# Will this change to a Trainium2 kernel pass its check?

The kernel runs 3 model parts in a row (electra, cnx2, lstm) on the 8 cores of one Trainium2 chip. It is written with Tile and Bass and kept as a source tree under src/, which a build step joins into one file. The check builds it, runs it in the instruction-level simulator with the race detector on, and compares the outputs with a reference. The source before the change passes.

## The change

~~~diff
--- a/src/common/stream.py
+++ b/src/common/stream.py
@@ -34,9 +34,9 @@
             while at < len(loads) and (k == len(groups) - 1 or sum(size(out) for _, out, _ in loads[first : at + 1]) <= total):
                 at += 1
             self.groups[key] = (loads[first:at], limit)
-    def advance(self, key):
+    def advance(self, key, after=None):
         self.vectors(self.vectors_later.pop(key, ()))
         loads, limit = self.groups.pop(key, ((), 0))
         if loads:
-            self.load(loads, self.env.tile(key)[:], limit)
+            self.load(loads, self.env.tile(key)[:] if after is None else after, limit)
 
--- a/src/loads.py
+++ b/src/loads.py
@@ -8,7 +8,14 @@
     env.stream.vectors(small + c_load.vector_loads(env))
     env.stream.vectors_later = {"e_got_a": ll["small"]}
     env.stream.load(now)
-    rest = c_load.loads(env, 0) + c_load.loads(env, 1) + ll["in"] + ll["back"] + ll["out"] + ll["up"] + ll["down"]
+    rest = c_load.loads(env, 0) + c_load.loads(env, 1) + ll["in"] + ll["back"]
     sizes = {"e_got_a": 3.1, "c_edges": 0.9, "c_hall_0_2": 0.6, "c_sizes_0": 0.7, "c_got_0_2": 1.4, "c_hall_1_2": 0.9, "c_sizes_1": 0.75}
-    env.stream.plan({key: (mb * 1e6, LIMIT) for key, mb in sizes.items()} | {"l_xin_2": (0, 300_000)}, rest)
+    env.stream.plan({key: (mb * 1e6, LIMIT) for key, mb in sizes.items()} | {"l_xin_2": (0, LIMIT)}, rest)
+    tail = ll["out"] + ll["up"] + ll["down"]
+    counts = {"state 0": 5, "state 1": 4, "state 2": 2, "state 3": 2, "state 4": 2, "state 5": 2, "state 6": 2, "state 7": 2, "state 8": 1}
+    at = 0
+    for key, n in counts.items():
+        env.stream.groups[key] = (tail[at : at + n], LIMIT)
+        at += n
+    assert at == len(tail), (at, len(tail))
 
--- a/src/lstm/chain.py
+++ b/src/lstm/chain.py
@@ -21,6 +21,7 @@
     ps = recur.drive(env, 0)
     for i in range(STEPS):
         recur.step(env, i, ps)
+        env.stream.advance(f"state {i}", env.tile("l_trail")[:, i])
         side.go("unpack", 1)
         if i + 1 < STEPS:
             ps = recur.drive(env, i + 1)
~~~

## Review

The diff takes the loads of out, up and down off the end of the planned list and puts them into nine groups released by advance with keys state 0 to state 8. What does the whole stream class do with a group, its limit and the release operand that the hunk in src/common/stream.py now takes from the caller?

~~~text
$ cat -n src/common/stream.py | sed -n '1,60p'
1	RING = 12
2	LIMIT = 4_000_000
3	def size(ap):
4	    n = 2
5	    for d in ap.shape:
6	        n *= d
7	    return n
8	class Stream:
9	    def __init__(self, env):
10	        self.env, self.groups, self.vectors_later = env, {}, {}
11	        self.rings = [[env.tc.alloc_semaphore(f"stream_{k}_{n}") for n in range(RING)] for k in range(2)]
12	        self.turn = 0
13	    def load(self, loads, after=None, limit=LIMIT):
14	        nc, ring = self.env.nc, self.rings[self.turn % 2]
15	        self.turn += 1
16	        if after is not None:
17	            nc.sync.keepalive_nop([nc.sync.lower_ap(after)])
18	        sizes = [size(out) for _, out, _ in loads]
19	        done, over = {}, 0
20	        with self.env.tc.tile_critical(name=f"stream_{self.turn}", done=done):
21	            for n, (name, out, in_) in enumerate(loads):
22	                while over < n and (sum(sizes[over : n + 1]) > limit or n - over >= RING):
23	                    nc.sync.wait_ge(ring[over % RING], 16 * (over // RING + 1))
24	                    over += 1
25	                nc.sync.dma_start(out=out, in_=in_).then_inc(ring[n % RING], 16)
26	                done.setdefault((ring[n % RING], 16 * (n // RING + 1)), []).append(self.env.tile(name)[:])
27	    def vectors(self, loads):
28	        for _, out, in_ in loads:
29	            self.env.nc.gpsimd.dma_start(out=out, in_=in_)
30	    def plan(self, groups, loads):
31	        at = 0
32	        for k, (key, (total, limit)) in enumerate(groups.items()):
33	            first = at
34	            while at < len(loads) and (k == len(groups) - 1 or sum(size(out) for _, out, _ in loads[first : at + 1]) <= total):
35	                at += 1
36	            self.groups[key] = (loads[first:at], limit)
37	    def advance(self, key):
38	        self.vectors(self.vectors_later.pop(key, ()))
39	        loads, limit = self.groups.pop(key, ((), 0))
40	        if loads:
41	            self.load(loads, self.env.tile(key)[:], limit)
~~~

Stream.load at lines 13 to 26 places a keepalive_nop for the release on nc.sync, then DMA starts on one of two alternating semaphore rings, with counts that restart at 16 in each group. From the hunk in src/lstm/chain.py: what runs around the new advance?

~~~text
$ cat -n src/lstm/chain.py | sed -n '1,60p'
1	from src.cnx2 import emit
2	from src.common.env import ACT
3	from src.common.warm import warm
4	from src.electra import emit as e_emit
5	from src.electra.config import SECOND
6	from src.lstm import project, recur, tail
7	from src.lstm.config import CHUNKS, STEPS
8	EMITS = ("cnx2 emit", "electra emit a", "electra emit b")
9	def run(env):
10	    side, projection = env.side, project.Projection(env)
11	    side.finish("electra b")
12	    env.nc.scalar.preload_act_table(ACT.Sigmoid)
13	    side.finish("lstm prepare")
14	    side.add("cnx2 emit", emit.emit(env))
15	    side.add("electra emit b", e_emit.emit(env, SECOND))
16	    side.add("unpack", emit.unpack(env))
17	    warm(env, 4)
18	    side.go("unpack")
19	    env.stream.advance("l_xin_2")
20	    names = [f"tail {c}" for c in range(len(CHUNKS))]
21	    ps = recur.drive(env, 0)
22	    for i in range(STEPS):
23	        recur.step(env, i, ps)
24	        side.go("unpack", 1)
25	        if i + 1 < STEPS:
26	            ps = recur.drive(env, i + 1)
27	        if i > 0:
28	            projection.step(i - 1)
29	            for c, (first, steps) in enumerate(CHUNKS):
30	                if first + steps == i:
31	                    side.add(names[c], tail.tail(env, c, projection.ps))
32	        side.share(EMITS, 3 if i < 4 else 1)
33	        warm(env, 1 if any(n in side.stages for n in names) else 6)
34	        for name in names:
35	            side.window(name, 2)
36	    warm(env, 6)
37	    projection.step(STEPS - 1)
38	    side.finish(*EMITS)
39	    side.add(names[-1], tail.tail(env, len(CHUNKS) - 1, projection.ps))
40	    side.race(names[-1])
~~~

Lines 13 to 26 of src/common/stream.py reuse a ring every second group. From the diff: where are the advance calls, the l_trail and l_xin_2 tiles, and the tail loads ll with out, up and down set up in src?

~~~text
$ grep -rnE 'stream\.|l_trail|l_xin|"(out|up|down|back)"|STEPS =|tile_critical|l_up|l_down|l_out' src
src/electra/chain.py:33:    env.stream.advance("e_got_a")
src/electra/chain.py:51:    env.stream.advance("c_edges")
src/electra/output.py:13:    ps = env.arena.bank(part.banks["out"], [128, K, n], name="out")
src/electra/mlp.py:12:    ps = env.arena.turn(part.banks["up"], [128, GROUP, n], name="up")
src/electra/mlp.py:26:    ps, last = env.arena.bank(part.banks["down"], [128, K, n], name="down"), (KH - 1, K - 1)
src/cnx2/down.py:6:    mlp, w = t("mlp"), t("down")
src/cnx2/down.py:10:        banks = [env.arena.turn(BANKS["down"], [128, n], name="down") for _ in piece]
src/cnx2/chain.py:9:    ("down", 0): ([("electra b", 2), ("cnx2 diagonals 1", 3)], 1),
src/cnx2/chain.py:12:    ("down", 1): ([("electra b", 2)], 1),
src/cnx2/chain.py:35:        env.stream.advance(f"c_hall_{b}_2")
src/cnx2/chain.py:43:        env.stream.advance(f"c_sizes_{b}")
src/cnx2/chain.py:47:        env.stream.advance(f"c_got_{b}_2")
src/cnx2/chain.py:50:            fill(env, "down", 0)
src/cnx2/chain.py:54:            fill(env, "down", 1)
src/cnx2/config.py:16:BANKS = {"prepare": (5, 6), "piece": (0, 1, 2), "sums": (3, 4), "up": (0, 1, 2), "total": 3, "down": (0, 1, 2, 3, 4)}
src/cnx2/plan.py:14:    conv, up, down, fold = (f"c_{stage}_{b}" for stage in ("conv", "up", "down", "fold"))
src/cnx2/plan.py:42:STAGES = ["c_window", *(f"c_{s}_{b}" for b in "01" for s in ("conv", "up", "down", "fold")), "c_emit"]
src/cnx2/up.py:12:    w, mlp, size = t("up"), t("mlp"), t("size")
src/cnx2/up.py:13:    ps = [env.arena.turn(BANKS["up"], [128, 8, OWN], name="up") for _ in range(HT)]
src/cnx2/emit.py:6:    env.exchange.gather(env.tile(f"l_xin_{p}")[:], env.tile("c_y")[:, at, :], "R p k c -> S p R k c")
src/cnx2/emit.py:11:            env.nc.vector.tensor_copy(x[:, piece[0] : piece[-1] + 1, r, :], env.tile(f"l_xin_{p}")[:, r])
src/rounds.py:7:THIRD_ROUND = ["l_xin_0", "l_xin_1", "l_xin_2", "l_trail", *(f"l_{t}_{i}" for i in range(len(CHUNKS)) for t in ("all_stats", "hin", "hall"))]
src/common/stream.py:20:        with self.env.tc.tile_critical(name=f"stream_{self.turn}", done=done):
src/common/pipeline.py:49:        with self.env.tc.tile_critical(name=f"{self.name}_{name}", done=done):
src/lstm/recur.py:7:    out = env.tile("l_trail")[:, i].rearrange("p q b s -> p q (b s)")
src/lstm/recur.py:21:    nc, trail, back = env.nc, env.tile("l_trail"), env.tile("l_back")
src/lstm/chain.py:19:    env.stream.advance("l_xin_2")
src/lstm/config.py:22:BANKS = {"prepare": (5, 6), "gates": (0, 1), "proj": (2, 3), "flip": (4,), "up": (5,), "down": (6, 6, 0, 1)}
src/lstm/mlp.py:9:    ps = env.arena.turn(BANKS["up"], [128, n], name="lup")
src/lstm/mlp.py:11:        nc.tensor.matmul(ps[:], lhsT=env.tile("l_up")[:, kt, m * 128 : (m + 1) * 128], rhs=t("hin")[:, kt, :], start=kt == 0, stop=kt == KT - 1)
src/lstm/mlp.py:21:    ps = env.arena.bank(BANKS["down"][i], [n, OWN], name="ldown")
src/lstm/mlp.py:25:            nc.tensor.matmul(ps[:], lhsT=t("hall")[:, r, m, :], rhs=env.tile("l_down")[:, HT * r + m, :], start=False, stop=(m, r) == (HT - 1, 7))
src/lstm/project.py:16:            nc.tensor.matmul(out, lhsT=env.tile("l_trail")[:, i + 1, q, b, :], rhs=env.tile("l_wo")[:, kt, :], start=False, stop=kt == KT - 1)
src/lstm/plan.py:7:    **{f"l_xin_{p}": ([128, 8, 2, 48], BF16, "c_fold_1", "l_recur") for p in range(3)},
src/lstm/plan.py:15:    "l_up": ([128, KT, MINE], BF16, "c_load", "l_tail"),
src/lstm/plan.py:16:    "l_down": ([128, 8 * HT, OWN], BF16, "c_load", "l_tail"),
src/lstm/plan.py:24:    "l_trail": ([128, STEPS + 1, 8, 2, SEQ], BF16, "c_fold_1", "l_tail"),
src/lstm/load.py:27:    up = by_unit("l_up", t("l_up")[:], i["w_mup"][:, :])
src/lstm/load.py:29:    down = [("l_down", t("l_down")[:, k : k + 4], wide[:, k : k + 4]) for k in range(0, 24, 4)]
src/lstm/load.py:30:    return {"in": w_in, "small": small, "back": back, "out": out, "up": up, "down": down}
(45 lines in all)
~~~

The new advance stands between recur.step and side.go in lines 22 to 24 of src/lstm/chain.py, and src/lstm/recur.py lines 7 and 21 name l_trail; src/lstm/plan.py line 24 gives it STEPS + 1 columns. Which engine or exchange writes column i in src/lstm/recur.py, and is column i or i + 1 the new state?

~~~text
$ cat -n src/lstm/recur.py | sed -n '1,60p'
1	from src.common.env import ACT, ALU
2	from src.lstm.config import BANKS, GATES, GROUPS, KT, SEQ, WIDE, XK, slot
3	def share_first(env):
4	    env.nc.vector.transpose(env.tile("l_hT")[:, 0, :], env.tile("l_h")[:])
5	    send(env, 0)
6	def send(env, i):
7	    out = env.tile("l_trail")[:, i].rearrange("p q b s -> p q (b s)")
8	    env.exchange.gather(out, env.tile("l_hT")[:, i % 2, :], "R (q u) c -> S (R u) q c", sizes={"u": 16}, key=f"state {i}")
9	def spots(ps):
10	    return [(ps[SEQ * j : SEQ * (j + 1)], slice(WIDE * j, WIDE * (j + 1))) for j in range(GROUPS)]
11	def drive(env, i):
12	    nc, x, w_in, b_in = env.nc, env.tile("l_x"), env.tile("l_in"), env.tile("l_bin")
13	    ps = env.arena.turn(BANKS["gates"], [128, GATES, WIDE], name="gates")
14	    for out, cols in spots(ps):
15	        nc.tensor.matmul(out, lhsT=env.tile("ones")[0:1, :SEQ], rhs=b_in[:, :, cols], start=True, stop=False)
16	    for k in range(XK):
17	        for out, cols in spots(ps):
18	            nc.tensor.matmul(out, lhsT=x[:, k, i * SEQ : (i + 1) * SEQ], rhs=w_in[:, k, :, cols], start=False, stop=False)
19	    return ps
20	def step(env, i, ps):
21	    nc, trail, back = env.nc, env.tile("l_trail"), env.tile("l_back")
22	    for kt in range(KT):
23	        q, b = slot(kt)
24	        for out, cols in spots(ps):
25	            mm = nc.tensor.matmul(out, lhsT=trail[:, i, q, b, :], rhs=back[:, kt, :, cols], start=False, stop=kt == KT - 1)
26	            env.exchange.read_early(mm, f"state {i}")
27	    act, gc, tmp, h, hT = (env.tile(f"l_{n}") for n in ("act", "gc", "tmp", "h", "hT"))
28	    nc.scalar.activation(act[:, 0:2], ps[:, 0:2], ACT.Sigmoid)
29	    nc.scalar.activation(gc[:, 0], ps[:, 2], ACT.Tanh)
30	    nc.scalar.activation(act[:, 2], ps[:, 3], ACT.Sigmoid)
31	    nc.vector.tensor_tensor(tmp[:, 0:2], act[:, 0:2], gc[:], ALU.mult)
32	    nc.vector.tensor_tensor(gc[:, 1], tmp[:, 0], tmp[:, 1], ALU.add)
33	    nc.scalar.activation(tmp[:, 2], gc[:, 1], ACT.Tanh)
34	    nc.vector.tensor_tensor(h[:, :WIDE], act[:, 2], tmp[:, 2], ALU.mult)
35	    nc.vector.transpose(hT[:, (i + 1) % 2, :], h[:])
36	    send(env, i + 1)
~~~

The grep pointed to src/lstm/load.py lines 27 to 30 for the tail loads. What are the numbers of the loads out, up and down that the counts in src/loads.py split over the states, and do they sum to the count of the diff?

~~~text
$ cat -n src/lstm/load.py | sed -n '1,32p'
1	import concourse.bass as bass
2	from src.common import vectors
3	from src.common.env import ALU
4	from src.lstm.config import BANKS, D, GATES, GROUPS, KT, OWN, SEQ, SLIM, WIDE, XK
5	from src.lstm.plan import HID
6	def mine(env, weight, gate=0):
7	    return weight[:, bass.ds(env.ranks["sync"] * OWN + gate * D, OWN)]
8	def by_unit(name, tile, weight):
9	    rows = weight.rearrange("(r k u) c -> r u k c", r=8, k=KT)
10	    return [(name, tile[SLIM * r : SLIM * (r + 1)], rows[r]) for r in range(8)]
11	def loads(env):
12	    i = {n.removeprefix("lstm_"): v for n, v in env.ins.items() if n.startswith("lstm_")}
13	    t, at = env.tile, bass.ds(env.ranks["gpsimd"] * OWN, OWN)
14	    w_in = []
15	    for g in range(GATES):
16	        for name, lo in (("l_in", 0), ("l_in2", 768)):
17	            w_in.append((name, t(name)[:, :, g, :], mine(env, i["w_in"][lo : lo + 768, :], g).rearrange("(k p) c -> p k c", p=128)))
18	    small = [("l_bin", t("l_bin")[:], i["b_in"][:].rearrange("(g c) -> g c", c=D).unsqueeze(0)[:, :, at])]
19	    for name, source in (("l_h", "h0"), ("l_c0", "c0")):
20	        for j in range(GROUPS):
21	            small.append((name, t(name)[j * SEQ : (j + 1) * SEQ, :WIDE], i[source][:, j * WIDE : (j + 1) * WIDE]))
22	    small += vectors.loads(env, "l_hid", HID)
23	    small += [(a, t(a)[:], i[b][:].unsqueeze(0)) for a, b in (("l_bo", "b_o"), ("l_bdown", "b_mdown"))]
24	    small += [(a, t(a)[:], i[b][:].unsqueeze(0).broadcast_to([128, OWN])) for a, b in (("l_g", "g_m"), ("l_b", "b_m"))]
25	    back = [load for g in range(GATES) for load in by_unit("l_back", t("l_back")[:, :, g, :], mine(env, i["w_back"][:, :], g))]
26	    out = by_unit("l_wo", t("l_wo")[:], i["w_o"][:, :])
27	    up = by_unit("l_up", t("l_up")[:], i["w_mup"][:, :])
28	    wide = i["w_mdown"][:, :].rearrange("(k p) c -> p k c", p=128)
29	    down = [("l_down", t("l_down")[:, k : k + 4], wide[:, k : k + 4]) for k in range(0, 24, 4)]
30	    return {"in": w_in, "small": small, "back": back, "out": out, "up": up, "down": down}
31	def clear_pads(env):
32	    env.nc.gpsimd.memset(env.tile("l_h")[:, WIDE:], 0.0)
~~~

The grep pointed to src/lstm/mlp.py lines 11 and 25 as readers of l_up and l_down. How do these lines stand relative to one another, and do they start or wait for any DMA on nc.sync that the new groups could now stand before or behind?

~~~text
$ cat -n src/lstm/mlp.py | sed -n '1,40p'
1	from src.common.env import ACT
2	from src.common.vectors import column
3	from src.lstm.config import BANKS, CHUNKS, HT, KT, OWN, SEQ
4	from src.lstm.norm import tiles
5	from src.lstm.plan import HID
6	from src.lstm.project import bias_row
7	def up(env, i, m):
8	    nc, t, n = env.nc, tiles(env, i), CHUNKS[i][1] * SEQ
9	    ps = env.arena.turn(BANKS["up"], [128, n], name="lup")
10	    for kt in range(KT):
11	        nc.tensor.matmul(ps[:], lhsT=env.tile("l_up")[:, kt, m * 128 : (m + 1) * 128], rhs=t("hin")[:, kt, :], start=kt == 0, stop=kt == KT - 1)
12	    nc.scalar.activation(t("hid")[:, m, :], ps[:], ACT.Relu, bias=column(env, "l_hid", HID, "lstm_b_mup")[:, m : m + 1])
13	def share(env, i, m):
14	    t, n = tiles(env, i), CHUNKS[i][1] * SEQ
15	    if n > 32:
16	        env.exchange.gather(t("hall")[:, :, m, :], t("hid")[:, m, :], "R p n -> S p R n")
17	    elif m == HT - 1:
18	        env.exchange.gather(t("hall")[:], t("hid")[:], "R p m n -> S p R m n")
19	def down(env, i):
20	    nc, t, n = env.nc, tiles(env, i), CHUNKS[i][1] * SEQ
21	    ps = env.arena.bank(BANKS["down"][i], [n, OWN], name="ldown")
22	    bias_row(env, ps[:], n, env.tile("l_bdown")[:])
23	    for m in range(HT):
24	        for r in range(8):
25	            nc.tensor.matmul(ps[:], lhsT=t("hall")[:, r, m, :], rhs=env.tile("l_down")[:, HT * r + m, :], start=False, stop=(m, r) == (HT - 1, 7))
26	        if m < HT - 1:
27	            yield None
28	    yield ps
~~~

Lines 25 to 30 of src/lstm/load.py give 8 loads of l_wo, 8 of l_up and 6 of l_down, 22 as the counts; l_up ends in state 5, l_down in state 8. Hazards: readers emitted before those loads, ring reuse, the exchange wait behind l_trail. src/lstm/chain.py uses CHUNKS, STEPS and side: where are they set, and gather and read_early?

~~~text
$ grep -rnE '^(CHUNKS|STEPS|SLIM|KT|SEQ|HT|OWN|MINE|.*CHUNKS.*=)|def (go|window|share|race|finish|add|gather|read_early|tail|tile)\(|read_early|"l_(wo|back)"|nc\.sync' src
src/electra/load.py:10:    queues = (nc.sync, nc.scalar, nc.sync, nc.scalar, nc.sync)
src/electra/load.py:14:    nc.sync.dma_start(out=t("e_wqk")[:, :, 64:128], in_=i["w_k"][:, :].rearrange("(k p) c -> p k c", p=128))
src/electra/load.py:17:    nc.sync.dma_start(out=t("e_bqk")[0:64, :], in_=i["b_q"][:].unsqueeze(1))
src/electra/load.py:18:    nc.sync.dma_start(out=t("e_bqk")[64:128, :], in_=i["b_k"][:].unsqueeze(1))
src/electra/load.py:19:    nc.sync.dma_start(out=t("e_bv")[:], in_=i["b_v"][:].unsqueeze(0))
src/cnx2/config.py:3:OWN, HALO = 48, 3
src/cnx2/config.py:6:HT = 3
src/cnx2/config.py:7:MINE = HT * 128
src/cnx2/window.py:8:def window(env):
src/cnx2/conv.py:15:def share(env, b, norm):
src/cnx2/fold.py:11:        env.exchange.read_early(mm, got.tensor.name)
src/cnx2/up.py:19:                env.exchange.read_early(mm, h.tensor.name)
src/schedule.py:33:        env.ranks = {"sync": nc.sync.partition_id(), "vector": nc.vector.partition_id(), "gpsimd": nc.gpsimd.partition_id()}
src/common/arena.py:35:    def tile(self, name):
src/common/stream.py:17:            nc.sync.keepalive_nop([nc.sync.lower_ap(after)])
src/common/stream.py:23:                    nc.sync.wait_ge(ring[over % RING], 16 * (over // RING + 1))
src/common/stream.py:25:                nc.sync.dma_start(out=out, in_=in_).then_inc(ring[n % RING], 16)
src/common/weave.py:8:    def add(self, name, stage):
src/common/weave.py:16:    def go(self, name, quanta=1):
src/common/weave.py:21:    def window(self, name, quanta):
src/common/weave.py:25:    def finish(self, *names):
src/common/weave.py:29:    def share(self, names, quanta):
src/common/weave.py:34:    def race(self, first):
src/common/env.py:25:    def tile(self, name):
src/common/exchange.py:23:    def read_early(self, reader, key):
src/common/exchange.py:26:    def gather(self, out, in_, pattern, landing=None, **how):
src/common/exchange.py:43:                nc.sync.dma_start(out=out, in_=landing)
src/common/norms.py:31:    def tile(self, what):
src/common/norms.py:33:    def add(self, tiles):
src/lstm/recur.py:21:    nc, trail, back = env.nc, env.tile("l_trail"), env.tile("l_back")
src/lstm/recur.py:26:            env.exchange.read_early(mm, f"state {i}")
src/lstm/config.py:3:KT = 12
src/lstm/config.py:6:HT = MINE // 128
src/lstm/config.py:21:CHUNKS = ((0, 4), (4, 4), (8, 3), (11, 1))
src/lstm/tail.py:6:def tail(env, i, ps):
src/lstm/mlp.py:13:def share(env, i, m):
src/lstm/project.py:9:        first, steps = next(c for c in CHUNKS if c[0] <= i < sum(c))
src/lstm/project.py:16:            nc.tensor.matmul(out, lhsT=env.tile("l_trail")[:, i + 1, q, b, :], rhs=env.tile("l_wo")[:, kt, :], start=False, stop=kt == KT - 1)
src/lstm/plan.py:11:    "l_back": ([128, KT, GATES, OWN], BF16, "c_load", "l_recur"),
src/lstm/plan.py:13:    "l_wo": ([128, KT, OWN], BF16, "c_load", "l_tail"),
(42 lines in all)
~~~

CHUNKS in src/lstm/config.py line 21 sum to 4 + 4 + 3 + 1 = 12 steps, and chunk 0 is (0, 4), so line 31 of src/lstm/chain.py adds tail 0 at i = 4; src/common/exchange.py lines 23 and 26 hold read_early and gather. From the grep, src/lstm/tail.py line 6 defines tail: in which quantum does it emit up and down?

~~~text
$ cat -n src/lstm/tail.py | sed -n '1,40p'
1	from src.common.env import ALU
2	from src.common.weave import AWAY
3	from src.lstm import mlp
4	from src.lstm.config import CHUNKS, HT, OWN, SEQ
5	from src.lstm.norm import normalize, share_statistics, tiles
6	def tail(env, i, ps):
7	    nc, t, (first, steps) = env.nc, tiles(env, i), CHUNKS[i]
8	    rows = slice(first * SEQ, (first + steps) * SEQ)
9	    nc.vector.tensor_tensor(t("z")[:], ps[:], t("res")[:], ALU.add)
10	    share_statistics(env, i)
11	    yield AWAY
12	    normalize(env, i)
13	    yield AWAY
14	    for m in range(HT):
15	        mlp.up(env, i, m)
16	        mlp.share(env, i, m)
17	        yield
18	    for ys in mlp.down(env, i):
19	        if ys is None:
20	            yield
21	    nc.vector.tensor_tensor(t("y")[:], ys[:], t("z")[:], ALU.add)
22	    every = env.dram["y2"]
23	    env.exchange.collect(every[rows, :], lambda r: every[rows, r * OWN : (r + 1) * OWN], t("y")[:], env.outs[2][rows, :])
~~~

In src/lstm/tail.py, lines 11 and 13 yield AWAY before and after normalize, lines 14 to 17 emit up for each m and line 18 emits down. src/common/weave.py lines 8 to 34 hold add, go, window and race: how many quanta does window(name, 2) give, and does AWAY end a window?

~~~text
$ cat -n src/common/weave.py | sed -n '1,45p'
1	DONE, AWAY = object(), object()
2	def run_all(stage):
3	    for _ in stage:
4	        pass
5	class Side:
6	    def __init__(self):
7	        self.stages = {}
8	    def add(self, name, stage):
9	        assert name not in self.stages, name
10	        self.stages[name] = stage
11	    def step(self, name):
12	        got = next(self.stages[name], DONE)
13	        if got is DONE:
14	            del self.stages[name]
15	        return got
16	    def go(self, name, quanta=1):
17	        for _ in range(quanta):
18	            if name not in self.stages:
19	                return
20	            self.step(name)
21	    def window(self, name, quanta):
22	        for _ in range(quanta):
23	            if name not in self.stages or self.step(name) in (AWAY, DONE):
24	                return
25	    def finish(self, *names):
26	        for name in names:
27	            while name in self.stages:
28	                self.step(name)
29	    def share(self, names, quanta):
30	        for name in names:
31	            while quanta and name in self.stages:
32	                self.step(name)
33	                quanta -= 1
34	    def race(self, first):
35	        while self.stages:
36	            for name in reversed([*self.stages]):
37	                self.window(name, 9 if name == first else 1)
~~~

window ends at AWAY (lines 21 to 24), so tail 0 uses i = 4 and 5 for its AWAYs, up m = 0, 1 at i = 6, then up m = 2 and down m = 0 at i = 7, if HT is 3: row HT * 7 is 21, loaded by state 8. The l_trail hazard remains: what does gather in src/common/exchange.py make a reader wait for?

~~~text
$ cat -n src/common/exchange.py | sed -n '1,60p'
1	from contextlib import ExitStack
2	from concourse import mybir
3	from concourse.replica_groups import get_cc_xor_peer_info
4	from src.common.env import CORES, GROUPS
5	class Exchange:
6	    def __init__(self, env):
7	        self.env, self.stack, self.round, self.taken = env, None, None, 0
8	        self.sent = {}
9	    def open(self, sems, landings, stream=None):
10	        self.stack, self.taken = ExitStack(), 0
11	        self.round = self.stack.enter_context(self.env.tc.collective(replica_groups=GROUPS, shared_outs=landings, sems=sems, stream=stream))
12	    def close(self):
13	        assert self.taken <= len(self.round.sems), (self.taken, len(self.round.sems))
14	        self.stack.close()
15	        self.round = None
16	    def send(self, pairs, landing, key=None, **pattern):
17	        sem, total, sent = self.round.sems[self.taken], 0, self.sent.setdefault(key or landing.tensor.name, [])
18	        self.taken += 1
19	        for out, in_ in pairs:
20	            total += self.round.remote_dma_broadcast_einops(out, in_, remote_sem=sem, **pattern)
21	            sent.append(self.round.last_trigger)
22	        self.round.wait_inc(sem, total, acquire=[landing])
23	    def read_early(self, reader, key):
24	        for trigger in self.sent[key]:
25	            self.env.tc.declare_no_dep(reader.ins, trigger.ins, reason="the arrival covers the data of every core")
26	    def gather(self, out, in_, pattern, landing=None, **how):
27	        self.send([(out, in_)], out if landing is None else landing, repeat=pattern, **how)
28	    def scatter(self, out, in_, pattern, landing=None, **how):
29	        self.send([(out, in_)], out if landing is None else landing, rearrange=pattern, **how)
30	    def collect(self, landing, spot, in_, out):
31	        nc, sem = self.env.nc, self.round.sems[self.taken]
32	        self.taken += 1
33	        ways = [[get_cc_xor_peer_info(chip + r, r) for r in range(CORES)] for chip in range(0, 128, CORES)]
34	        counts = {tuple(way.peer_dma_mask.bit_count() for way in chip) for chip in ways}
35	        assert len(counts) == 1, counts
36	        for arm in self.env.tc.SwitchCoreId([mybir.EngineType.Pool, mybir.EngineType.SP], n=128):
37	            rank = arm.logical % CORES
38	            way = ways[arm.logical // CORES][rank]
39	            how = dict(pid=way.peer_pid, routing_id=way.peer_routing_id, dma_engine_mask=way.peer_dma_mask)
40	            self.round.remote_dma(spot(rank), in_, remote_sem=sem, **how)
41	            if rank == 0:
42	                self.round.wait_inc(sem, sum(*counts), acquire=[landing])
43	                nc.sync.dma_start(out=out, in_=landing)
~~~

Lines 16 to 25 of src/common/exchange.py put an acquire of the landing behind each gather, and read_early drops only the named matmul's dependency on its own triggers, so the nop keeps its wait. A risk left is row 21 of l_down, read before state 8. How do the libraries or pages treat a read of unwritten SBUF?

~~~text
$ grep -rnE '[Uu]ninit|[Uu]nwritten|never written|not (been )?written|before (it is|being|any) writ|read.before.writ' lib/concourse
(library or docs, not printed)
~~~

lib/concourse/bass_interp_rust.pyi lines 453 to 465 keep the check on by default: a read of unwritten bytes, or of bytes now another tensor's, raises. Whether the arena region below l_down held another tensor then matters less. HT is MINE // 128 in src/lstm/config.py line 6: what is MINE, so which l_down rows does m = 0 read?

~~~text
$ cat -n src/lstm/config.py | sed -n '1,28p'
1	D, GATES, SEQ, STEPS, OWN = 1536, 4, 32, 12, 192
2	GROUPS, WIDE, SLIM = 4, 48, 16
3	KT = 12
4	XK = 6
5	HIDDEN, MINE = 3072, 384
6	HT = MINE // 128
7	EPS = 1e-5
8	SPLIT = ("core_a", "core_b", "hbm")
9	SHARDS = {
10	    "lstm_h0": (None, SPLIT),
11	    "lstm_c0": (None, SPLIT),
12	    "lstm_w_o": (None, SPLIT),
13	    "lstm_b_o": (SPLIT,),
14	    "lstm_g_m": (SPLIT,),
15	    "lstm_b_m": (SPLIT,),
16	    "lstm_w_mup": (None, SPLIT),
17	    "lstm_b_mup": (SPLIT,),
18	    "lstm_w_mdown": (None, SPLIT),
19	    "lstm_b_mdown": (SPLIT,),
20	}
21	CHUNKS = ((0, 4), (4, 4), (8, 3), (11, 1))
22	BANKS = {"prepare": (5, 6), "gates": (0, 1), "proj": (2, 3), "flip": (4,), "up": (5,), "down": (6, 6, 0, 1)}
23	def slot(kt):
24	    j, t = divmod(kt, 3)
25	    return (2 * j + t, 0) if t < 2 else (2 * j, 1)
~~~

MINE is 384 (line 5), so HT = 384 // 128 = 3 (line 6), and src/lstm/mlp.py line 25 with m = 0 and r = 7 reads l_down row 3 * 7 + 0 = 21. That row is in the load for k = 20 to 23, the single load of state 8, yet the matmul is emitted at i = 7. Does the check stop on this read, or does the build object first?

## Verdict

1. The change splits the 22 loads of l_wo (8), l_up (8) and l_down (6) into groups emitted after recur.step(i); before, they stood at the end of the list planned over the keys up to l_xin_2, whose advance is at src/lstm/chain.py line 19, ahead of the step loop.
2. l_wo: state 1 brings the loads to 5 + 4 = 9, so all 8 are emitted before projection.step(0) at i = 1. Closed.
3. l_up: state 5 ends its eight. Tail 0 is added at i = 4 and meets AWAY at i = 4 and 5 (src/lstm/tail.py lines 11 and 13; src/common/weave.py lines 21 to 24), so up starts at i = 6. Closed.
4. l_down: two quanta at i = 6 run up m = 0 and 1. At i = 7 the first runs up m = 2, the second mlp.down m = 0 with r = 0 to 7, up to row 3 * 7 = 21. State 7 has brought 5 + 4 + 2 * 6 = 21 loads; rows 20 to 23 are the 22nd, emitted at i = 8. The read precedes its write in program order. The simulator's default check raises on such bytes. This weighs most and likely fires.
5. The l_trail release keeps its wait: read_early exempts only the matmuls passed to it. Still open: the clearing of the reused stream rings and waits on nc.sync; weighed as less likely.

Forecast: bad read.

## The check

~~~text
tile_stack_electra_cnx2_lstm.py: 47 modules, 1440 lines
E   concourse.bass_interp.WorkerFailure: Worker process crashed during simulation: 2 (exit code 1), 6 (exit code 1), 7 (exit code 1), 8 (exit code 1)
E   Worker 2 raised RuntimeError: Attempt to read data for sbuf tensor l_down_189 (id: 37) accessed memory that's uninitialized [len(self.mem_ids) = 223]
E   caused by RuntimeError: in instruction I-3485: OpDebugInfo(OpDebugInfoData { op_name: None, tensorizer_id: None, filename: Some("tile_stack_electra_cnx2_lstm.py"), lineno: Some(1317), bass_funcname: Some("lstm_mlp__down"), kernel_name: Some("test_tile_stack_electra_cnx2_lstm:timed_kernel"), 
E   (The other workers' errors are in this exception's `raised`, and on stderr.)
1 failed
~~~

## Finding the cause

The check named a read of uninitialized l_down in lstm_mlp__down, which agrees with the row 21 found at i = 7; the build itself passed. With state 7 taking three loads and state 8 dropped, the total stays 5 + 4 + 2 * 5 + 3 = 22. Does the check then pass, or does another read or wait of the changed stream show?

The message names an uninitialized read of l_down in lstm_mlp__down. side.window in src/lstm/chain.py line 35 steps tail 0 by two quanta per step, ended early by AWAY: AWAY at i = 4 and at i = 5, up m = 0 and 1 at i = 6, up m = 2 and then down m = 0 at i = 7. The matmul of src/lstm/mlp.py line 25 reads rows 3 * r, up to 21. The counts that the change adds in src/loads.py emit 5 + 4 + 2 * 6 = 21 of the 22 loads by state 7, so the last, rows 20 to 23 of l_down, is emitted at i = 8, after its reader in program order.

~~~diff
--- a/src/loads.py
+++ b/src/loads.py
@@ -12,7 +12,7 @@
     sizes = {"e_got_a": 3.1, "c_edges": 0.9, "c_hall_0_2": 0.6, "c_sizes_0": 0.7, "c_got_0_2": 1.4, "c_hall_1_2": 0.9, "c_sizes_1": 0.75}
     env.stream.plan({key: (mb * 1e6, LIMIT) for key, mb in sizes.items()} | {"l_xin_2": (0, LIMIT)}, rest)
     tail = ll["out"] + ll["up"] + ll["down"]
-    counts = {"state 0": 5, "state 1": 4, "state 2": 2, "state 3": 2, "state 4": 2, "state 5": 2, "state 6": 2, "state 7": 2, "state 8": 1}
+    counts = {"state 0": 5, "state 1": 4, "state 2": 2, "state 3": 2, "state 4": 2, "state 5": 2, "state 6": 2, "state 7": 3}
     at = 0
     for key, n in counts.items():
         env.stream.groups[key] = (tail[at : at + n], LIMIT)
~~~

The check likely passes: advance for state 7 stands before side.window at i = 7, so the load of rows 20 to 23 is emitted before the first down matmul, which then waits for it. The unread clearing of the stream rings is the remaining doubt.

~~~text
tile_stack_electra_cnx2_lstm.py: 47 modules, 1440 lines
Relative error of output 0 in the simulator: 2.749e-03
Relative error of output 1 in the simulator: 4.247e-03
Relative error of output 2 in the simulator: 5.148e-03
1 passed
~~~

## Why

The counts in src/loads.py spread the 22 loads of l_wo, l_up and l_down over the keys state 0 to state 8, so 21 were emitted by state 7 and the load of l_down rows 20 to 23 came at i = 8. Tail 0 is added at i = 4, and side.window (src/lstm/chain.py line 35) brings it at i = 7 to mlp.down with m = 0, where src/lstm/mlp.py line 25 reads rows up to 21. The changed kernel stopped on uninitialized l_down in lstm_mlp__down. Moving that load alone to state 7, whose advance stands before side.window, made the check pass. In these runs, the kernel failed with one l_down load emitted after a down matmul that reads its rows, and held with all l_down loads emitted before the first down matmul.

Read before the verdict: src/common/stream.py:1-60, src/lstm/chain.py:1-60, src/lstm/recur.py:1-60, src/lstm/load.py:1-32, src/lstm/mlp.py:1-40, src/lstm/tail.py:1-40, src/common/weave.py:1-45, src/common/exchange.py:1-60, src/lstm/config.py:1-28.
